# Will this change to a Trainium2 kernel pass its check?

The kernel runs 3 model parts in a row (fastc, vitl, phimoe) on the 8 cores of one Trainium2 chip. It is written with Tile and Bass and kept as a source tree under src/, which a build step joins into one file. The check builds it, runs it in the instruction-level simulator with the race detector on, and compares the outputs with a reference. The source before the change passes.

## The change

~~~diff
--- a/src/common/exchange.py
+++ b/src/common/exchange.py
@@ -1,5 +1,6 @@
 from contextlib import contextmanager
 from concourse import mybir
+from src.common.engines import whole
 from src.common.names import EVERYONE
 class Opened:
     def __init__(self, cc):
@@ -13,11 +14,12 @@
 def opened(m, outs, sends, stream=None):
     with m.tc.collective(replica_groups=EVERYONE, shared_outs=outs, sems=sends, stream=stream) as cc:
         yield Opened(cc)
-def everyone(m, moves, stream=None):
-    with opened(m, [out for out, *_ in moves], len(moves), stream) as cc:
+def aside(m, behind, *moves):
+    with opened(m, [out for out, *_ in moves], len(moves), "aside") as cc:
+        m.nc.gpsimd.keepalive_nop([m.nc.gpsimd.lower_ap(whole(t)) for t in behind])
         cc.send(*moves)
 def in_written_order(m):
-    return m.tc.manual_schedule(engines={mybir.EngineType.Pool})
+    return m.tc.manual_schedule(engines={mybir.EngineType.Pool, mybir.EngineType.SP})
 def to_all(out, src, pattern, **sizes):
     return out, src, "repeat", pattern, sizes or None
 def swap(out, src, pattern, **sizes):
--- a/src/fastc/attend.py
+++ b/src/fastc/attend.py
@@ -1,6 +1,6 @@
 from src.common.attention import Attention
 from src.common.engines import section
-from src.common.exchange import everyone, swap
+from src.common.exchange import swap
 from src.common.warm import keep_warm
 from src.fastc.config import GROUPS, HALO, OWN, ROWS, WINDOW
 from src.fastc.plan import ORDER, ROW_TILES
@@ -40,6 +40,6 @@
         done.act = [f.qT, f.rinv, m.const.half, *f.PT, *m.arena.pairs[2:]]
         done.dve = [f.part, f.top, f.rinv, f.mix_send, m.arena.pairs[0], m.arena.pairs[1], m.arena.pairs[3]]
         done.pool = [f.kT, f.rest, *f.PT]
-def to_owners(m, f):
-    everyone(m, [swap(f.mix_got[:, :, :].rearrange("p g (r c) -> p g r c", c=64), f.mix_send[:, :, :, :], "R p S g c -> S p g R c")])
+def to_owners(f):
+    return swap(f.mix_got[:, :, :].rearrange("p g (r c) -> p g r c", c=64), f.mix_send[:, :, :, :], "R p S g c -> S p g R c")
 
--- a/src/fastc/final.py
+++ b/src/fastc/final.py
@@ -1,5 +1,5 @@
 from src.common.engines import section
-from src.common.exchange import everyone, to_all
+from src.common.exchange import to_all
 from src.common.names import ALU
 from src.common.norms import normalize
 from src.fastc.config import EPS, GROUPS, HALO, OWN, ROWS
@@ -28,9 +28,9 @@
         done.act = [f.hT, m.arena.pairs[3]]
         done.dve = [f.x, f.y0, s.stats, s.mv, s.rstd, s.xn, f.hT, *f.bc.values(), v.bias, v.bv2, v.cols.cols, m.arena.pairs[1], m.arena.pairs[3]]
         done.pool = [s.rstd, s.mv, m.const.half]
-def to_next(m, f, v):
-    everyone(m, [to_all(v.c_all[:, :, :].rearrange("p k (r t) -> p k r t", t=OWN), f.hT[:, :, HALO : HALO + OWN], "R p k t -> S p k R t")])
-def to_rows(m, f, y0_all):
+def to_next(f, v):
+    return to_all(v.c_all[:, :, :].rearrange("p k (r t) -> p k r t", t=OWN), f.hT[:, :, HALO : HALO + OWN], "R p k t -> S p k R t")
+def to_rows(f, y0_all):
     rows = y0_all[:, :].rearrange("(r g p) f -> g r p f", g=2, p=80)
-    everyone(m, [to_all(rows[0], f.y0[HALO:ROWS, 0, :], "R p f -> S R p f"), to_all(rows[1], f.y0[0:80, 1, :], "R p f -> S R p f")], stream="rows")
+    return to_all(rows[0], f.y0[HALO:ROWS, 0, :], "R p f -> S R p f"), to_all(rows[1], f.y0[0:80, 1, :], "R p f -> S R p f")
 
--- a/src/fastc/qkv.py
+++ b/src/fastc/qkv.py
@@ -1,5 +1,5 @@
 from src.common.engines import Banks, section
-from src.common.exchange import in_written_order, opened, swap
+from src.common.exchange import swap
 from src.common.names import ACT, ALU
 from src.common.norms import normalize, turn
 from src.fastc.config import EPS, HALO, OWN, WINDOW
@@ -68,14 +68,10 @@
         act.did(nc.scalar.activation(out=f.rinv[:, 1:2], in_=m.const.half[0:84, 0:1], func=ACT.Exp))
         done.pe = [m.const.ones, f.rows, f.hT, f.wv, m.arena.pairs[2]]
         done.act = [f.va, f.vb, f.rinv, m.const.half, m.arena.pairs[2]]
-def to_heads(m, f):
-    with in_written_order(m):
-        with opened(m, [f.qT[0:64, :], f.kT[0:64, :]], 2) as cc:
-            queries_keys(m, f)
-            cc.send(swap(f.qT[0:64, HALO : HALO + 1280].rearrange("p (r t) -> p r t", t=OWN), f.qk[0:64, :, :], "R p S t -> S p R t"),
-                    swap(f.kT[0:64, :].rearrange("p (r t) -> p r t", t=OWN), f.qk[64:128, :, :], "R p S t -> S p R t"))
-        with opened(m, [f.V[:, :, 0:64]], 2, stream="values") as cc:
-            values(m, f)
-            cc.send(swap(f.V[:, 0:8, 0:64], f.va[:, :, :], "R p S c -> S p R c"),
-                    swap(f.V[:, 8:10, 0:64], f.vb[:, :, :], "R (j p) S c -> S (R p) j c", p=16))
+def to_heads(f):
+    return (swap(f.qT[0:64, HALO : HALO + 1280].rearrange("p (r t) -> p r t", t=OWN), f.qk[0:64, :, :], "R p S t -> S p R t"),
+            swap(f.kT[0:64, :].rearrange("p (r t) -> p r t", t=OWN), f.qk[64:128, :, :], "R p S t -> S p R t"))
+def values_to_heads(f):
+    return (swap(f.V[:, 0:8, 0:64], f.va[:, :, :], "R p S c -> S p R c"),
+            swap(f.V[:, 8:10, 0:64], f.vb[:, :, :], "R (j p) S c -> S (R p) j c", p=16))
 
--- a/src/phimoe/config.py
+++ b/src/phimoe/config.py
@@ -3,6 +3,6 @@
 EPS = 1e-6
 SCALE = 0.088388348
 COLS, IDENT32, MASK = 210496, 210944, 211456
-SMALL, X_ALL = 12288, 18432
-MIX_ALL, MIX_ORD, Y2, Y2_ALL, NORM = 34816, 35840, 36864, 43008, 47104
+SMALL, SMALL_END, X_ALL = 12288, 18432, 43008
+Y2_ALL, NORM, MIX_ALL, MIX_ORD, Y2 = 18432, 22528, 34816, 35840, 36864
 
--- a/src/phimoe/leave.py
+++ b/src/phimoe/leave.py
@@ -1,10 +1,9 @@
 from src.common.engines import section
-from src.common.exchange import everyone, to_all
+from src.common.exchange import to_all
 from src.common.names import ALU
 from src.phimoe.config import OWN, ROWS
 def leave(m, h):
     nc, pe, dve = m.nc, m.pe, m.dve
-    everyone(m, [to_all(h.mix_all[:, :, :], h.mix[:, :], "R p f -> S p R f")])
     with section(m, "ph_leave") as done:
         by_half = h.mix_all[:, :, :].rearrange("p (v a) (h b) -> p a v h b", a=2, b=OWN)
         for a in range(2):
@@ -19,5 +18,8 @@
         dve.did(nc.vector.tensor_tensor(h.y2[:, :], ps, xr, ALU.add))
         done.pe = [h.mixT, h.wo, m.arena.pairs[0]]
         done.dve = [h.mix_all, h.mixT, h.x_all, h.y2, m.arena.pairs[0]]
-    everyone(m, [to_all(h.y2_all[:, :].rearrange("p (r f) -> p r f", f=256), h.y2[:, :], "R p f -> S p R f")])
+def mix_to_all(h):
+    return to_all(h.mix_all[:, :, :], h.mix[:, :], "R p f -> S p R f")
+def y2_to_all(h):
+    return to_all(h.y2_all[:, :].rearrange("p (r f) -> p r f", f=256), h.y2[:, :], "R p f -> S p R f")
 
--- a/src/phimoe/qkv.py
+++ b/src/phimoe/qkv.py
@@ -1,10 +1,11 @@
-from src.common.exchange import everyone, to_all
+from src.common.exchange import to_all
 from src.common.names import ALU
 from src.common.norms import normalize
 from src.phimoe.config import EPS, OWN, ROWS
-def enter(m, v, h, y1_all):
-    everyone(m, [to_all(h.x_all[:, :, :], v.y1[96:128, :], "R p f -> S p R f")])
-    everyone(m, [to_all(y1_all[:, :].rearrange("(r p) f -> r p f", p=128), v.y1[:, :], "R p f -> S R p f")], stream="rows")
+def last_rows(v, h):
+    return to_all(h.x_all[:, :, :], v.y1[96:128, :], "R p f -> S p R f")
+def to_rows(v, y1_all):
+    return to_all(y1_all[:, :].rearrange("(r p) f -> r p f", p=128), v.y1[:, :], "R p f -> S R p f")
 def qkv(m, h):
     nc, pe, act, dve, s = m.nc, m.pe, m.act, m.dve, h.norm
     half = m.pid_dve & 1
--- a/src/phimoe/state.py
+++ b/src/phimoe/state.py
@@ -2,7 +2,7 @@
 from src.common.names import BF16, F32
 from src.common.norms import NormScratch
 from src.common.stream import RING, RING_AT, SLOT
-from src.phimoe.config import COLS, IDENT32, MASK, MIX_ALL, MIX_ORD, NORM, OWN, ROWS, SMALL, X_ALL, Y2, Y2_ALL
+from src.phimoe.config import COLS, IDENT32, MASK, MIX_ALL, MIX_ORD, NORM, OWN, ROWS, SMALL, SMALL_END, X_ALL, Y2, Y2_ALL
 class Phimoe:
     def __init__(self, m, stream):
         at, i = m.arena.at, m.ins
@@ -31,7 +31,7 @@
         self.PT_new = place("ph_PT_new", [OWN, 64], BF16)
         self.stats = place("ph_stats", [64, 8], F32)
         self.mix = place("ph_mix", [128, 64], BF16)
-        assert self.next <= X_ALL
+        assert self.next <= SMALL_END
         self.mix_all = at("ph_mix_all", [128, 8, 64], BF16, MIX_ALL)
         self.mixT = at("ph_mixT", [128, 16, ROWS], BF16, MIX_ORD)
         self.y2 = at("ph_y2", [ROWS, 256], BF16, Y2)
--- a/src/schedule.py
+++ b/src/schedule.py
@@ -1,57 +1,79 @@
+from src.common.exchange import aside, in_written_order, opened
 from src.common.names import BF16
 from src.common.stream import Stream
 from src.fastc import attend as fc_attend
 from src.fastc.conv import conv
 from src.fastc.ffn import ffn
 from src.fastc.final import final, to_next, to_rows
-from src.fastc.qkv import to_heads
+from src.fastc.qkv import queries_keys, to_heads, values, values_to_heads
 from src.fastc.start import Meanwhile, load_small, start
 from src.fastc.state import Fastc
 from src.phimoe import attend as ph_attend
-from src.phimoe.leave import leave
+from src.phimoe.leave import leave, mix_to_all, y2_to_all
 from src.phimoe.prepare import prepare
-from src.phimoe.qkv import enter as ph_enter
+from src.phimoe.qkv import last_rows
+from src.phimoe.qkv import to_rows as y1_to_rows
 from src.phimoe.state import Phimoe
 from src.vitl import attend as vl_attend
 from src.vitl.enter import enter
 from src.vitl.fold import Fold
 from src.vitl.mlp import mlp, project
 from src.vitl.state import Vitl
+def fastc(m, f, v, h, stream):
+    start(m, f, stream)
+    with opened(m, [f.qT[0:64, :], f.kT[0:64, :]], 2) as cc:
+        ffn(m, f, f.xin, "f1", f.f1up, f.f1down, Meanwhile(m, f), (0, 3))
+        queries_keys(m, f)
+        cc.send(*to_heads(f))
+    with opened(m, [f.V[:, :, 0:64]], 2, "values") as cc:
+        values(m, f)
+        cc.send(*values_to_heads(f))
+    stream.start(4, 5, 6, behind=(f.kT, f.V))
+    with opened(m, [f.mix_got[:, :, :]], 1) as cc:
+        fc_attend.attend(m, f)
+        cc.send(fc_attend.to_owners(f))
+    load_small(m, f, v, h)
+    stream.start(7, 8, 9, behind=(f.mix_got,))
+    with opened(m, [v.c_all[:, :, :]], 1) as cc:
+        conv(m, f)
+        stream.start(10, 11)
+        ffn(m, f, f.x, "f2", f.f2up, f.f2down, Fold(m, v), (0, 9))
+        final(m, f, v)
+        cc.send(to_next(f, v))
+def vitl(m, f, v, h, stream, y0_all):
+    prepare(m, v, h)
+    stream.start(12, 13, behind=(v.c_all,))
+    aside(m, (v.c_all,), *to_rows(f, y0_all))
+    with opened(m, [v.mix_got[:, :, :]], 1) as cc:
+        enter(m, v)
+        stream.start(14)
+        v.load_late(m, y0_all)
+        vl_attend.attend(m, v)
+        cc.send(vl_attend.to_owners(v))
+    m.nc.sync.dma_start(out=m.outs[0][:, :], in_=y0_all[:, :])
+    project(m, v)
+    with opened(m, [h.x_all[:, :, :]], 1) as cc:
+        stream.start(15)
+        mlp(m, v, h.norm)
+        cc.send(last_rows(v, h))
+    stream.start(16, 17)
+def phimoe(m, v, h, y1_all):
+    aside(m, (h.x_all,), y1_to_rows(v, y1_all))
+    m.nc.sync.dma_start(out=m.outs[1][:, :], in_=y1_all[:, :])
+    with opened(m, [h.mix_all[:, :, :]], 1) as cc:
+        ph_attend.attend(m, h)
+        cc.send(mix_to_all(h))
+    with opened(m, [h.y2_all[:, :]], 1) as cc:
+        leave(m, h)
+        cc.send(y2_to_all(h))
+    m.nc.sync.dma_start(out=m.outs[2][:, :], in_=h.y2_all[:, :])
 def run(m):
-    nc, outs = m.nc, m.outs
-    y0_all = nc.dram_tensor("y0_all", [1280, 512], BF16)
-    y1_all = nc.dram_tensor("y1_all", [1024, 1024], BF16)
+    y0_all = m.nc.dram_tensor("y0_all", [1280, 512], BF16)
+    y1_all = m.nc.dram_tensor("y1_all", [1024, 1024], BF16)
     stream = Stream(m)
     f, v, h = Fastc(m, stream), Vitl(m, stream), Phimoe(m, stream)
-    start(m, f, stream)
-    ffn(m, f, f.xin, "f1", f.f1up, f.f1down, Meanwhile(m, f), (0, 3))
-    to_heads(m, f)
-    stream.start(4, 5, 6, behind=(f.kT, f.V))
-    fc_attend.attend(m, f)
-    fc_attend.to_owners(m, f)
-    load_small(m, f, v, h)
-    stream.start(7, 8, 9, behind=(f.mix_got,))
-    conv(m, f)
-    stream.start(10, 11)
-    ffn(m, f, f.x, "f2", f.f2up, f.f2down, Fold(m, v), (0, 9))
-    final(m, f, v)
-    to_next(m, f, v)
-    prepare(m, v, h)
-    stream.start(12, 13, behind=(v.c_all,))
-    to_rows(m, f, y0_all)
-    enter(m, v)
-    stream.start(14)
-    v.load_late(m, y0_all)
-    nc.sync.dma_start(out=outs[0][:, :], in_=y0_all[:, :])
-    vl_attend.attend(m, v)
-    vl_attend.to_owners(m, v)
-    project(m, v)
-    stream.start(15)
-    mlp(m, v, h.norm)
-    stream.start(16, 17)
-    ph_enter(m, v, h, y1_all)
-    nc.sync.dma_start(out=outs[1][:, :], in_=y1_all[:, :])
-    ph_attend.attend(m, h)
-    leave(m, h)
-    nc.sync.dma_start(out=outs[2][:, :], in_=h.y2_all[:, :])
+    with in_written_order(m):
+        fastc(m, f, v, h, stream)
+        vitl(m, f, v, h, stream, y0_all)
+        phimoe(m, v, h, y1_all)
 
--- a/src/vitl/attend.py
+++ b/src/vitl/attend.py
@@ -1,6 +1,6 @@
 from src.common.attention import Attention
 from src.common.engines import section
-from src.common.exchange import everyone, swap
+from src.common.exchange import swap
 from src.common.names import ACT
 from src.vitl.plan import ORDER
 def items(m, v):
@@ -28,6 +28,6 @@
         done.pe = [v.qT, v.kT, v.V, v.top, m.const.minus, *v.PT, *m.arena.pairs]
         done.act = [v.qT, v.rinv, m.const.half, *v.PT, *m.arena.pairs[2:]]
         done.dve = [v.top, v.rinv, v.mix_send, m.arena.pairs[0], m.arena.pairs[1], m.arena.pairs[3]]
-def to_owners(m, v):
-    everyone(m, [swap(v.mix_got[:, :, :], v.mix_send[:, :, :, :].rearrange("p s h c -> p s (h c)"), "R p S f -> S p R f")])
+def to_owners(v):
+    return swap(v.mix_got[:, :, :], v.mix_send[:, :, :, :].rearrange("p s h c -> p s (h c)"), "R p S f -> S p R f")
 
~~~

## Review

The change rewrites src/schedule.py around long collective contexts, moves phimoe offsets in src/phimoe/config.py and adds aside in src/common/exchange.py. What does src/common/exchange.py hold before the change, and how does Opened.send issue the sends?

~~~text
$ cat -n src/common/exchange.py | sed -n '1,40p'
1	from contextlib import contextmanager
2	from concourse import mybir
3	from src.common.names import EVERYONE
4	class Opened:
5	    def __init__(self, cc):
6	        self.cc, self.sems = cc, iter(cc.sems)
7	    def send(self, *moves):
8	        for out, src, kind, pattern, sizes in moves:
9	            sem = next(self.sems)
10	            inc = self.cc.remote_dma_broadcast_einops(out, src, remote_sem=sem, sizes=sizes, **{kind: pattern})
11	            self.cc.wait_inc(sem, inc, acquire=[out])
12	@contextmanager
13	def opened(m, outs, sends, stream=None):
14	    with m.tc.collective(replica_groups=EVERYONE, shared_outs=outs, sems=sends, stream=stream) as cc:
15	        yield Opened(cc)
16	def everyone(m, moves, stream=None):
17	    with opened(m, [out for out, *_ in moves], len(moves), stream) as cc:
18	        cc.send(*moves)
19	def in_written_order(m):
20	    return m.tc.manual_schedule(engines={mybir.EngineType.Pool})
21	def to_all(out, src, pattern, **sizes):
22	    return out, src, "repeat", pattern, sizes or None
23	def swap(out, src, pattern, **sizes):
24	    return out, src, "rearrange", pattern, sizes or None
~~~

The lines show that send issues each broadcast and then a wait_inc that acquires the output. The addresses of the moved phimoe tiles still need their neighbours. Which tiles of src/ are placed in the arena, and at which offsets?

~~~text
$ grep -rnE '\bat\(|place\(|offset=|_AT\b|RING|SLOT' src
src/vitl/state.py:5:from src.common.stream import RING_AT, SLOT
src/vitl/state.py:13:        self.ba16 = at("vl_ba16", [128, 8], BF16, SMALL)
src/vitl/state.py:14:        self.bias = at("vl_bias", [128, 2], F32, SMALL + 32)
src/vitl/state.py:15:        self.bv = at("vl_bv", [1, 128], BF16, SMALL + 64)
src/vitl/state.py:16:        self.bv2 = at("vl_bv2", [1, 128], BF16, SMALL + 320)
src/vitl/state.py:17:        self.top = at("vl_top", [128, 16], BF16, COLS + 608)
src/vitl/state.py:18:        self.rinv = at("vl_rinv", [128, 4], F32, COLS + 640)
src/vitl/state.py:19:        self.c_all = at("vl_c_all", [128, 4, 1280], BF16, C_ALL)
src/vitl/state.py:20:        self.qT = at("vl_qT", [128, 2, 1024], BF16, QT)
src/vitl/state.py:21:        self.kT = at("vl_kT", [128, 2, 1024], BF16, KT)
src/vitl/state.py:22:        self.V = at("vl_V", [128, 8, 2, 66], BF16, V)
src/vitl/state.py:23:        self.PT = [at(f"vl_PT{j}", [128, 8, 256], BF16, PT + 4096 * j) for j in range(2)]
src/vitl/state.py:24:        self.mix_send = at("vl_mix_send", [128, 8, 2, 64], BF16, MIX_SEND)
src/vitl/state.py:25:        self.mix_got = at("vl_mix_got", [128, 8, 128], BF16, MIX_GOT)
src/vitl/state.py:26:        self.mixT = at("vl_mixT", [128, 8, 128], BF16, MIXT)
src/vitl/state.py:27:        self.xr = at("vl_xr", [128, 512], BF16, XR)
src/vitl/state.py:28:        self.b_o = at("vl_b_o", [1, 1024], BF16, B_O)
src/vitl/state.py:29:        self.b_down = at("vl_b_down", [128, 1024], BF16, B_DOWN)
src/vitl/state.py:30:        self.x = at("vl_x", [128, 1, 1024], F32, X1)
src/vitl/state.py:31:        self.xb = at("vl_xb", [128, 1024], F32, XB)
src/vitl/state.py:33:        self.hT = at("vl_hT", [128, 8, 128], BF16, HT)
src/vitl/state.py:34:        self.hid = at("vl_hid", [128, 32, 128], BF16, HID)
src/vitl/state.py:35:        self.y1 = at("vl_y1", [128, 1024], BF16, Y1)
src/vitl/state.py:36:        self.raw, self.folded = (stream.place(n, 6, b, k, 384) for n, b, k in (("vl_raw", 0, 8), ("vl_folded", 6144, 4)))
src/vitl/state.py:37:        self.low = at("vl_low", [128, 384], F32, RING_AT + 6 * SLOT + 9216)
src/common/arena.py:10:    def at(self, name, shape, dtype, offset):
src/common/arena.py:15:        return self.nc.alloc_sbuf_tensor_at(name, shape, dtype, offset=self.base + offset)
src/common/stream.py:3:SLOT = 16384
src/common/stream.py:4:RING = 8
src/common/stream.py:5:RING_AT = 61440
src/common/stream.py:13:        t = self.place(name, slot, inner, src.shape[0] // 128, src.shape[1])
src/common/stream.py:16:    def place(self, name, slot, inner, k, n):
src/common/stream.py:17:        return self.m.arena.at(name, [128, k, n], BF16, RING_AT + (slot % RING) * SLOT + inner)
src/common/consts.py:5:        self.ident = at("ident", [128, 128], BF16, offset)
src/common/consts.py:6:        self.minus = at("minus", [128, 128], BF16, offset + 256)
src/common/consts.py:7:        self.ones = at("ones", [128, 512], BF16, offset + 512)
src/common/consts.py:8:        self.half = at("half", [128, 8], F32, offset + 1536)
src/common/columns.py:11:        self.rows = m.arena.at(name + "_rows", [rows, 128], BF16, offset)
src/common/columns.py:12:        self.cols = m.arena.at(name + "_cols", [128, rows], F32, offset + 256)
src/common/attention.py:11:        for c in order.replace(" ", ""):
(108 lines in all)
~~~

The grep showed SLOT 16384, RING 8 and RING_AT 61440 in src/common/stream.py. On which engine does start issue its loads, and what does behind do?

~~~text
$ cat -n src/common/stream.py | sed -n '1,60p'
1	from src.common.engines import section, whole
2	from src.common.names import BF16
3	SLOT = 16384
4	RING = 8
5	RING_AT = 61440
6	def hold(m, tensors):
7	    if tensors:
8	        m.nc.sync.keepalive_nop([m.nc.sync.lower_ap(whole(t)) for t in tensors])
9	class Stream:
10	    def __init__(self, m):
11	        self.m, self.loads = m, {}
12	    def add(self, name, slot, inner, src):
13	        t = self.place(name, slot, inner, src.shape[0] // 128, src.shape[1])
14	        self.load(name, slot, t, [(t[:, :, :], src.rearrange("(k p) n -> p k n", p=128))])
15	        return t
16	    def place(self, name, slot, inner, k, n):
17	        return self.m.arena.at(name, [128, k, n], BF16, RING_AT + (slot % RING) * SLOT + inner)
18	    def load(self, name, slot, tensor, moves):
19	        self.loads.setdefault(slot, []).append((name, tensor, moves))
20	    def start(self, *slots, behind=()):
21	        with section(self.m, "load") as done:
22	            hold(self.m, behind)
23	            self.emit(done, *slots)
24	            next(iter(done.more.values())).extend(behind)
25	    def emit(self, done, *slots):
26	        for s in slots:
27	            for name, tensor, moves in self.loads.pop(s):
28	                sem = self.m.tc.alloc_semaphore("in_" + name)
29	                for out, src in moves:
30	                    self.m.nc.sync.dma_start(out=out, in_=src).then_inc(sem, 16)
31	                done.more[(sem, 16 * len(moves))] = [tensor]
~~~

Placements use named constants, such as C_ALL and MIXT, whose values are not yet shown. Hazard 1 is bytes that peers may now write early: x_all at 43008 to 59392 during vl_mlp. What offsets have C_ALL, X1, Y1, MIX_GOT and the rest?

~~~text
$ cat -n src/vitl/config.py | sed -n '1,12p'
1	TOKENS, WIDTH, HIDDEN, HEADS = 1024, 1024, 4096, 16
2	FIRST = 256
3	OWN = 128
4	EPS = 1e-5
5	SLOPE = 1.702
6	COLS, SMALL = 208896, 209920
7	PT, Y1, V, MIX_SEND, MIX_GOT, MIXT, XR, B_O, X1, QT, KT, C_ALL = (
8	    2048, 10240, 13952, 18432, 20480, 22528, 24576, 25600, 27648, 43008, 47104, 51200)
9	HID = 2048
10	XB, B_DOWN, NORM, HT = 31744, 35840, 37888, 40064 + 32
~~~

The vitl offsets C_ALL, X1, Y1 and MIX_GOT came from the same table. Hazard 2 is the receivers of fastc, qT, kT, mix_got, and the vitl c_all, opened before ffn, attend and conv. Where do the fastc tiles lie?

~~~text
$ cat -n src/fastc/state.py | sed -n '1,75p'
1	from src.common.columns import Columns
2	from src.common.names import BF16, F32
3	from src.common.norms import NormScratch
4	from src.fastc.config import BCAST, BROW, COLS, DIAG, GROUPS, HALO, HT, MASK, MIX, NORM, OWN, ROWS, S, TAPS, TRIG, WINDOW, X
5	KEYS_EARLY = ["g_f1", "b_f1", "b_f1up"]
6	KEYS = ["g_a", "b_a", "g_c", "b_c", "b_pw1", "g_dw", "b_dw", "g_f2", "b_f2", "b_f2up"]
7	ROW_KEYS = ["b_f1down", "b_v", "b_o", "b_pw1", "b_pw2", "b_f2down"]
8	class Fastc:
9	    def __init__(self, m, stream):
10	        at, i = m.arena.at, m.ins
11	        v = lambda k: i["fastc_" + k]
12	        self.early = Columns(m, "fc_early", [(k, v(k)) for k in KEYS_EARLY], COLS)
13	        self.late = Columns(m, "fc", [(k, v(k)) for k in KEYS], COLS + 384, spare=8)
14	        self.taps = Columns(m, "fc_taps", [("taps", v("taps").rearrange("j f -> (j f)"))], COLS + 1024)
15	        self.rows = at("fc_rows", [128, 2, 512], BF16, BROW)
16	        self.row_at = {k: (32 * (j % 4), j // 4) for j, k in enumerate(ROW_KEYS)}
17	        self.bc = {k: at("fc_bc_" + k, [ROWS, 512], BF16, BCAST + 1024 * j) for j, k in enumerate(["g_out", "b_out"])}
18	        self.x = at("fc_x", [ROWS, GROUPS, 512], F32, X)
19	        self.norm = NormScratch(m, "fc_n", ROWS, GROUPS, 512, NORM)
20	        self.hT = at("fc_hT", [128, 4, WINDOW], BF16, HT)
21	        self.diag = at("fc_diag", [128, 4, TAPS, 128], BF16, DIAG)
22	        self.angles = at("fc_angles", [80, 2, 2, 32], BF16, BCAST + 3072)
23	        self.trig = at("fc_trig", [80, 2, 2, 4, 32], BF16, BCAST + 2048)
24	        self.trigT = at("fc_trigT", [128, 2, OWN], BF16, TRIG)
25	        self.rot = at("fc_rot", [128, 128], BF16, TRIG + 640)
26	        self.mask = at("fc_mask", [128, 2], F32, MASK)
27	        self.xin = at("fc_xin", [ROWS, GROUPS, 512], BF16, S)
28	        self.hid = at("fc_hid", [128, 16, WINDOW], BF16, S + 2048)
29	        self.raw = at("fc_raw", [128, 8, OWN], BF16, S)
30	        self.straight = at("fc_straight", [128, 2, 2 * OWN], BF16, S + 2560)
31	        self.turned = at("fc_turned", [128, 2, 2 * OWN], BF16, S + 3840)
32	        self.wqk = at("fc_wqk", [128, 4, 8, 2, 64], BF16, S + 8192)
33	        self.qk = at("fc_qk", [128, 8, OWN], BF16, S + 16384)
34	        self.va = at("fc_va", [128, 8, 64], BF16, S + 18944)
35	        self.vb = at("fc_vb", [32, 8, 64], BF16, S + 19968)
36	        self.qT = at("fc_qT", [128, HALO + 1280 + HALO], BF16, S + 20992)
37	        self.kT = at("fc_kT", [128, 1280], BF16, S + 23584)
38	        self.V = at("fc_V", [128, 10, 66], BF16, S + 26144)
39	        self.rest = at("fc_rest", [128, 2, 128], BF16, S + 27488)
40	        self.PT = [at(f"fc_PT{j}", [128, 10 * WINDOW + 48], BF16, S + 3456 * j) for j in range(2)]
41	        self.part = at("fc_part", [128, 10, 2], F32, S + 28000)
42	        self.top = at("fc_top", [128, 10], BF16, S + 28096)
43	        self.rinv = at("fc_rinv", [ROWS, 4], F32, S + 28128)
44	        self.mix_send = at("fc_mix_send", [ROWS, 8, GROUPS, 64], BF16, MIX)
45	        self.mix_got = at("fc_mix_got", [ROWS, GROUPS, 512], BF16, MIX + 2048)
46	        self.gate = at("fc_gate", [128, 4, WINDOW], F32, S)
47	        self.u = at("fc_u", [128, 4, 224], BF16, S + 2688)
48	        self.y0 = at("fc_y0", [ROWS, GROUPS, 512], BF16, S + 8192)
49	        add = stream.add
50	        self.f1up = [add(f"f1up{j}", 0, 4096 * j, v("w_f1up")[:, 512 * j : 512 * j + 512]) for j in range(4)]
51	        self.f1down = [add("f1down", 1, 0, v("w_f1down"))]
52	        self.wq, self.wk, self.wv, self.wo = (add("fc_w" + c, 2, 4096 * j, v("w_" + c)) for j, c in enumerate("qkvo"))
53	        self.pw1, self.pw2 = add("pw1", 3, 0, v("w_pw1")), add("pw2", 3, 8192, v("w_pw2"))
54	        self.f2up = [add(f"f2up{j}", 4, 8192 * j, v("w_f2up")[:, 1024 * j : 1024 * j + 1024]) for j in range(2)]
55	        self.f2down = [add("f2down", 5, 0, v("w_f2down"))]
56	    def cols(self, key, k=0):
57	        return (self.early if key in KEYS_EARLY else self.late)(key, k)
58	    def qk_bias(self, h):
59	        c = self.late.n - 8 + h
60	        return self.late.cols[:, c : c + 1]
61	    def row(self, key):
62	        p, c = self.row_at[key]
63	        return self.rows[p : p + 1, c, :]
64	    def one(self, m, key, n=ROWS):
65	        p, _ = self.row_at[key]
66	        return m.const.ones[p : p + 1, 0:n]
~~~

The state file gives placements. Hazard 3 is h.norm, moved to 22528 while the vitl project and mlp sections use vitl tiles. Which tiles do vl_project and vl_mlp read and write, and when?

~~~text
$ cat -n src/vitl/mlp.py | sed -n '1,80p'
1	from src.common.engines import Banks, section
2	from src.common.names import ACT, ALU
3	from src.common.norms import normalize, turn
4	from src.common.warm import keep_warm
5	from src.vitl.config import EPS, SLOPE
6	def turn_mix(m, v):
7	    nc, ticks = m.nc, []
8	    for i, line in enumerate((m.act, m.dve)):
9	        ps = m.arena.bank16(6 + i)[:, 0:512]
10	        for j in range(4):
11	            t = nc.tensor.transpose(ps[:, 128 * j : 128 * j + 128], v.mix_got[:, 4 * i + j, :], m.const.ident[:, :])
12	        line.wait(m.pe.did(t))
13	        out = v.mixT[:, 4 * i : 4 * i + 4, :].rearrange("p k t -> p (k t)")
14	        ticks.append(line.did(nc.scalar.copy(out=out, in_=ps) if line is m.act else nc.vector.tensor_copy(out=out, in_=ps)))
15	    return ticks
16	def add_mix(m, v):
17	    nc, pe, dve = m.nc, m.pe, m.dve
18	    mixT, ready = turn_mix(m, v), []
19	    for c in range(2):
20	        ps, cols = m.arena.bank(4 + c), slice(512 * c, 512 * c + 512)
21	        nc.tensor.matmul(ps, lhsT=m.const.ones[0:1, 0:128], rhs=v.b_o[:, cols], start=True, stop=False)
22	        for k in range(8):
23	            pe.wait(mixT[k // 4])
24	            last = nc.tensor.matmul(ps, lhsT=v.mixT[:, k, :], rhs=v.wo[:, k, cols], start=False, stop=k == 7)
25	        dve.wait(pe.did(last))
26	        ready.append(dve.did(nc.vector.tensor_tensor(v.x[:, 0, cols], ps, v.xr[:, :], ALU.add)))
27	    return ready
28	def project(m, v):
29	    nc, pool, s = m.nc, m.pool, v.norm
30	    with section(m, "vl_project") as done:
31	        keep_warm(m, 12)
32	        ready = add_mix(m, v)
33	        xn = normalize(m, v.x, s, EPS, [ready])
34	        b = v.cols.at["b_up"]
35	        pool.did(nc.gpsimd.tensor_scalar(v.cols.cols[:, b : b + 32], v.cols.cols[:, b : b + 32], SLOPE, None, ALU.mult))
36	        pool.wait(ready[1])
37	        pool.did(nc.gpsimd.tensor_tensor(v.xb[:, :], v.x[:, 0, :], v.b_down[:, :], ALU.add))
38	        turn(m, s, v.hT, (6, 7), xn, lambda k: v.cols("g_m", k), lambda k: v.cols("b_m", k), warm=(9,))
39	        done.pe = [v.mix_got, m.const.ident, m.const.ones, v.b_o, v.mixT, v.wo, s.xn, m.arena.pairs[0], m.arena.pairs[2], m.arena.pairs[3]]
40	        done.act = [v.mixT, v.hT, v.cols.cols, m.arena.pairs[3]]
41	        done.dve = [v.mixT, v.hT, v.cols.cols, v.x, v.xr, s.stats, s.mv, s.rstd, s.xn, m.arena.pairs[2], m.arena.pairs[3]]
42	        done.pool = [s.rstd, s.mv, m.const.half, v.cols.cols, v.x, v.xb, v.b_down]
43	def mlp(m, v, next_norm):
44	    nc, pe, act, dve = m.nc, m.pe, m.act, m.dve
45	    with section(m, "vl_mlp") as done:
46	        next_norm.clear(m)
47	        banks, hid = Banks(m, (0, 1, 2, 3)), []
48	        for t in range(32):
49	            b = banks.take()
50	            ps = m.arena.bank(b)[:, 0:128]
51	            for k in range(8):
52	                last = nc.tensor.matmul(ps, lhsT=v.up[t // 8][:, k, t % 8 * 128 : t % 8 * 128 + 128], rhs=v.hT[:, k, :], start=k == 0, stop=k == 7)
53	            act.wait(pe.did(last))
54	            if t % 8 == 7 and t < 24:
55	                done.more[pe.now()] = [v.up[t // 8]]
56	            hid.append(act.did(nc.scalar.activation(out=v.hid[:, t, :], in_=ps, func=ACT.Silu, scale=SLOPE, bias=v.cols("b_up", t))))
57	            banks.give(b, hid[t])
58	        for t in range(32):
59	            pe.wait(hid[t])
60	            for c in range(2):
61	                last = nc.tensor.matmul(m.arena.bank(4 + c), lhsT=v.hid[:, t, :], rhs=v.down[t // 8][:, t % 8, 512 * c : 512 * c + 512], start=t == 0, stop=t == 31)
62	        act.did(nc.scalar.activation(out=v.rinv[:, 0:1], in_=m.const.half[:, 0:1], func=ACT.Exp))
63	        dve.wait(pe.did(last))
64	        for c in range(2):
65	            cols = slice(512 * c, 512 * c + 512)
66	            dve.did(nc.vector.scalar_tensor_tensor(v.y1[:, cols], m.arena.bank(4 + c), 1 / SLOPE, v.xb[:, cols], ALU.mult, ALU.add))
67	        done.pe = [v.up[3], *v.down, v.hT, v.hid, *m.arena.pairs[0:3]]
68	        done.act = [v.hid, v.rinv, m.const.half, v.cols.cols, m.arena.pairs[0], m.arena.pairs[1]]
69	        done.dve = [v.y1, v.xb, m.arena.pairs[2]]
70	        done.pool = [next_norm.mv]
~~~

The size of the norm scratch decides how far the moved h.norm reaches from 22528. What are the tiles and sizes of NormScratch, and which engines touch them?

~~~text
$ cat -n src/common/norms.py | sed -n '1,50p'
1	from src.common.names import ACT, ALU, BF16, F32
2	from src.common.warm import keep_warm
3	class NormScratch:
4	    def __init__(self, m, name, rows, groups, width, offset):
5	        self.rows, self.groups, self.width = rows, groups, width
6	        self.parts = max(1, width // 512)
7	        n = groups * self.parts * 6 * 4
8	        self.stats = m.arena.at(name + "_stats", [rows, groups, self.parts, 6], F32, offset)
9	        offset += (n + 31) // 32 * 32
10	        self.mv = m.arena.at(name + "_mv", [128, groups, 2], F32, offset)
11	        self.rstd = m.arena.at(name + "_rstd", [128, groups], F32, offset + 32)
12	        self.xn = m.arena.at(name + "_xn", [rows, groups, width], BF16, offset + 64)
13	    def clear(self, m):
14	        return m.pool.did(m.nc.gpsimd.memset(self.mv[:, :, :], 1.0))
15	def normalize(m, x, s, eps, ready=(None, None)):
16	    nc, dve, pool = m.nc, m.dve, m.pool
17	    w = s.width // s.parts
18	    var = []
19	    for g in range(s.groups):
20	        for c in range(s.parts):
21	            dve.wait(ready[g][c] if isinstance(ready[g], list) else ready[g])
22	            t = dve.did(nc.vector.bn_stats(out=s.stats[:, g, c, :], in_=x[:, g, c * w : (c + 1) * w]))
23	        dve.wait(t)
24	        dve.wait(dve.did(nc.vector.bn_aggr(out=s.mv[0 : s.rows, g, :], in_=s.stats[:, g, :, :])))
25	        var.append(dve.did(nc.vector.tensor_scalar(s.mv[0 : s.rows, g, 1:2], s.mv[0 : s.rows, g, 1:2], eps, None, ALU.add)))
26	    root = []
27	    for g in range(s.groups):
28	        pool.wait(var[g])
29	        root.append(pool.did(nc.gpsimd.tensor_tensor(s.rstd[:, g : g + 1], s.mv[:, g, 1:2], m.const.half[:, 0:1], ALU.pow)))
30	    out = []
31	    for g in range(s.groups):
32	        dve.wait(root[g])
33	        out.append(dve.did(nc.vector.tensor_scalar(s.xn[:, g, :], x[:, g, :], s.mv[0 : s.rows, g, 0:1], s.rstd[0 : s.rows, g : g + 1], ALU.subtract, ALU.mult)))
34	    return out
35	def turn(m, s, out, banks, xn, gain=None, bias=None, func=ACT.Identity, warm=(0, 0)):
36	    nc, pe = m.nc, m.pe
37	    n = s.groups * s.rows
38	    per = s.width // 256
39	    assert per * n <= 1024
40	    turned = {}
41	    for g in range(s.groups):
42	        keep_warm(m, warm[g])
43	        pe.wait(xn[g])
44	        for i, b in enumerate(banks):
45	            for j in range(per):
46	                k = i * per + j
47	                to = m.arena.bank16(b)[:, j * n + g * s.rows : j * n + (g + 1) * s.rows]
48	                last = nc.tensor.transpose(to, s.xn[:, g, k * 128 : (k + 1) * 128], m.const.ident[0 : s.rows, 0 : s.rows])
49	            turned[i] = pe.did(last)
50	    ticks = []
~~~

Hazard 3: h.norm starts at 22528, xn spans 22656 to 24704, and of h.norm mlp touches mv alone; hid, hT, xb and y1, which it also uses, lie elsewhere. Which values have S, X, HT, MIX, NORM, BCAST and DIAG in fastc?

~~~text
$ cat -n src/fastc/config.py | sed -n '1,20p'
1	TOKENS, WIDTH, HIDDEN, HEADS = 1280, 512, 2048, 8
2	OWN, HALO = 160, 4
3	ROWS, GROUPS = 84, 2
4	WINDOW = ROWS * GROUPS
5	EPS = 1e-5
6	TAPS = 9
7	COLS, BROW, BCAST, X, MIX, NORM, HT, DIAG, TRIG, MASK, S = 2048, 4096, 6144, 9856, 13952, 18048, 20224, 21568, 30784, 32704, 32768
~~~

The fastc offsets in src/fastc/state.py lines 12 to 48 come with that table. Hazard 2 holds for the conv section, whose accesses now follow the ready signal for c_all. Which tiles does conv touch?

~~~text
$ cat -n src/fastc/conv.py | sed -n '1,80p'
1	from src.common.engines import Banks, section
2	from src.common.names import ACT, ALU
3	from src.common.norms import normalize, turn
4	from src.common.warm import keep_warm
5	from src.fastc.config import EPS, GROUPS, HALO, ROWS, TAPS, WINDOW
6	def project(m, f, key, w, hT):
7	    nc, pe, dve, out = m.nc, m.pe, m.dve, []
8	    for g in range(GROUPS):
9	        ps = m.arena.bank(4 + g)[0:ROWS, :]
10	        nc.tensor.matmul(ps, lhsT=f.one(m, key), rhs=f.row(key), start=True, stop=False)
11	        for k in range(4):
12	            pe.wait(hT[k // 2])
13	            last = nc.tensor.matmul(ps, lhsT=f.hT[:, k, g * ROWS : (g + 1) * ROWS], rhs=w[:, k, :], start=False, stop=k == 3)
14	        dve.wait(pe.did(last))
15	        out.append(dve.did(nc.vector.tensor_tensor(f.x[:, g, :], ps, f.x[:, g, :], ALU.add)))
16	    return out
17	def turn_mix(m, f):
18	    nc, pe, act, dve = m.nc, m.pe, m.act, m.dve
19	    ticks = []
20	    for i, line in enumerate((act, dve)):
21	        for j in range(2):
22	            for g in range(GROUPS):
23	                c = j * WINDOW + g * ROWS
24	                k = 2 * i + j
25	                t = nc.tensor.transpose(m.arena.bank16(6 + i)[:, c : c + ROWS], f.mix_got[:, g, k * 128 : (k + 1) * 128], m.const.ident[0:ROWS, 0:ROWS])
26	        line.wait(pe.did(t))
27	        out, src = f.hT[:, 2 * i : 2 * i + 2, :].rearrange("p k t -> p (k t)"), m.arena.bank16(6 + i)[:, 0 : 2 * WINDOW]
28	        ticks.append(line.did(nc.scalar.copy(out=out, in_=src) if line is act else nc.vector.tensor_copy(out=out, in_=src)))
29	    return ticks
30	def gated(m, f, hT):
31	    nc, pe, act, dve, pool = m.nc, m.pe, m.act, m.dve, m.pool
32	    gates, values = Banks(m, (0, 1)), Banks(m, (2, 3))
33	    for t in range(4):
34	        b = gates.take()
35	        ps = m.arena.bank(b)[:, 0:WINDOW]
36	        for k in range(4):
37	            pe.wait(hT[k // 2])
38	            last = nc.tensor.matmul(ps, lhsT=f.pw1[:, k, 512 + t * 128 : 640 + t * 128], rhs=f.hT[:, k, :], start=k == 0, stop=k == 3)
39	        act.wait(pe.did(last))
40	        gate = act.did(nc.scalar.activation(out=f.gate[:, t, :], in_=ps, func=ACT.Tanh, scale=0.5, bias=f.cols("b_pw1", 4 + t)))
41	        gates.give(b, gate)
42	        b = values.take()
43	        ps = m.arena.bank(b)[:, 0:WINDOW]
44	        nc.tensor.matmul(ps, lhsT=f.row("b_pw1")[:, t * 128 : t * 128 + 128], rhs=f.one(m, "b_pw1", WINDOW), start=True, stop=False)
45	        for k in range(4):
46	            last = nc.tensor.matmul(ps, lhsT=f.pw1[:, k, t * 128 : t * 128 + 128], rhs=f.hT[:, k, :], start=False, stop=k == 3)
47	        dve.wait(pe.did(last), gate)
48	        made = dve.did(nc.vector.scalar_tensor_tensor(f.u[:, t, HALO : HALO + WINDOW], f.gate[:, t, :], 1.0, ps, ALU.add, ALU.mult))
49	        values.give(b, made)
50	    dve.wait(made)
51	    for side, c in ((0, HALO), (1, WINDOW)):
52	        made = dve.did(nc.vector.tensor_scalar(f.u[:, :, c : c + HALO], f.u[:, :, c : c + HALO], f.mask[:, side : side + 1], None, ALU.mult))
53	    return made
54	def conv(m, f):
55	    nc, pe, act, dve, pool, s = m.nc, m.pe, m.act, m.dve, m.pool, f.norm
56	    with section(m, "conv") as done:
57	        for c in (slice(0, HALO), slice(HALO + WINDOW, 224)):
58	            zero = pool.did(nc.gpsimd.memset(f.u[:, :, c], 0.0))
59	        keep_warm(m, 12)
60	        x = project(m, f, "b_o", f.wo, turn_mix(m, f))
61	        done.more[m.pe.now()] = [f.wo]
62	        xn = normalize(m, f.x, s, EPS, x)
63	        hT = turn(m, s, f.hT, (6, 7), xn, lambda k: f.cols("g_c", k), lambda k: f.cols("b_c", k), warm=(4, 5))
64	        pe.wait(gated(m, f, hT), zero)
65	        conved = []
66	        for g in range(GROUPS):
67	            for t in range(4):
68	                ps = m.arena.bank(4 + g)[:, t * 128 : t * 128 + 128]
69	                for j in range(TAPS):
70	                    c = g * ROWS + j
71	                    last = nc.tensor.matmul(ps, lhsT=f.u[:, t, c : c + 128], rhs=f.diag[:, t, j, :], start=j == 0, stop=j == TAPS - 1)
72	            conved.append(pe.did(last))
73	        xn = normalize(m, m.arena.pairs[2][0:ROWS, :, :], s, EPS, conved)
74	        hT = turn(m, s, f.hT, (6, 7), xn, lambda k: f.cols("g_dw", k), lambda k: f.cols("b_dw", k), ACT.Silu, warm=(0, 6))
75	        pe.wait(xn[1])
76	        project(m, f, "b_pw2", f.pw2, hT)
77	        done.pe = [f.mix_got, m.const.ident, m.const.ones, f.rows, f.hT, s.xn, f.pw1, f.u, f.diag, f.pw2, *m.arena.pairs]
78	        done.act = [f.hT, f.gate, f.late.cols, m.arena.pairs[0], m.arena.pairs[3]]
79	        done.dve = [f.x, s.stats, s.mv, s.rstd, s.xn, f.hT, f.late.cols, f.gate, f.u, f.mask, *m.arena.pairs[1:]]
80	        done.pool = [s.rstd, s.mv, m.const.half, f.u]
~~~

Conv was one side; ffn f2 and its extra work are another. Which tiles does ffn touch in the c_all context?

~~~text
$ cat -n src/fastc/ffn.py | sed -n '1,60p'
1	from src.common.engines import Banks, section
2	from src.common.names import ACT, ALU
3	from src.common.norms import normalize, turn
4	from src.fastc.config import EPS, GROUPS, HIDDEN, ROWS, WINDOW
5	def ffn(m, f, x, tag, up, down, meanwhile, warm):
6	    nc, pe, act, dve, s = m.nc, m.pe, m.act, m.dve, f.norm
7	    cols, rows = HIDDEN // len(up), 16 // len(down)
8	    key = "b_" + tag + "down"
9	    with section(m, "ffn_" + tag) as done:
10	        xn = normalize(m, x, s, EPS)
11	        meanwhile.before()
12	        hT = turn(m, s, f.hT, (6, 7), xn, lambda k: f.cols("g_" + tag, k), lambda k: f.cols("b_" + tag, k), warm=warm)
13	        meanwhile.emit()
14	        banks, hid = Banks(m, (0, 1, 2, 3)), []
15	        for t in range(16):
16	            b = banks.take()
17	            ps, w, c = m.arena.bank(b)[:, 0:WINDOW], up[t * 128 // cols], t * 128 % cols
18	            for k in range(4):
19	                pe.wait(hT[k // 2])
20	                last = nc.tensor.matmul(ps, lhsT=w[:, k, c : c + 128], rhs=f.hT[:, k, :], start=k == 0, stop=k == 3)
21	            act.wait(pe.did(last))
22	            hid.append(act.did(nc.scalar.activation(out=f.hid[:, t, :], in_=ps, func=ACT.Silu, bias=f.cols(f"b_{tag}up", t))))
23	            banks.give(b, hid[t])
24	        for g in range(GROUPS):
25	            ps = m.arena.bank(4 + g)[0:ROWS, :]
26	            nc.tensor.matmul(ps, lhsT=f.one(m, key), rhs=f.row(key), start=True, stop=False)
27	            for k in range(16):
28	                pe.wait(hid[k])
29	                last = nc.tensor.matmul(ps, lhsT=f.hid[:, k, g * ROWS : (g + 1) * ROWS], rhs=down[k // rows][:, k % rows, :], start=False, stop=k == 15)
30	            dve.wait(pe.did(last))
31	            dve.did(nc.vector.scalar_tensor_tensor(f.x[:, g, :], ps, 0.5, x[:, g, :], ALU.mult, ALU.add))
32	        cols = (f.early if tag == "f1" else f.late).cols
33	        done.pe = [*up, *down, f.rows, m.const.ident, m.const.ones, f.hid, f.hT, s.xn, *m.arena.pairs]
34	        done.act = [cols, m.arena.pairs[0], m.arena.pairs[1], m.arena.pairs[3], f.hT, f.hid]
35	        done.dve = [f.x, s.stats, s.mv, s.rstd, s.xn, f.hT, cols, m.arena.pairs[2], m.arena.pairs[3]] + [x] * (x is not f.x)
36	        done.pool = [s.rstd, s.mv, m.const.half]
37	        meanwhile.last(done)
~~~

Conv and ffn list no tile in 51200 to 61440. The final section also runs inside that context, the last one in it. What do final and its scratch tiles touch, and could any lie in 51200 to 61440?

~~~text
$ cat -n src/fastc/final.py | sed -n '1,37p'
1	from src.common.engines import section
2	from src.common.exchange import everyone, to_all
3	from src.common.names import ALU
4	from src.common.norms import normalize
5	from src.fastc.config import EPS, GROUPS, HALO, OWN, ROWS
6	from src.vitl.fold import fold_bias
7	def final(m, f, v):
8	    nc, pe, act, dve, pool, s = m.nc, m.pe, m.act, m.dve, m.pool, f.norm
9	    with section(m, "final") as done:
10	        xn = normalize(m, f.x, s, EPS)
11	        made = []
12	        for g in range(GROUPS):
13	            dve.wait(xn[g])
14	            dve.wait(dve.did(nc.vector.tensor_tensor(f.x[:, g, :], s.xn[:, g, :], f.bc["g_out"][:, :], ALU.mult)))
15	            made.append(dve.did(nc.vector.tensor_tensor(f.y0[:, g, :], f.x[:, g, :], f.bc["b_out"][:, :], ALU.add)))
16	        fold_bias(m, v)
17	        xn = normalize(m, f.y0, s, EPS, made)
18	        for i, line in enumerate((act, dve)):
19	            for g in range(GROUPS):
20	                pe.wait(xn[g])
21	                for j in range(2):
22	                    c, k = j * 2 * ROWS + g * ROWS, 2 * i + j
23	                    t = nc.tensor.transpose(m.arena.bank16(6 + i)[:, c : c + ROWS], s.xn[:, g, k * 128 : (k + 1) * 128], m.const.ident[0:ROWS, 0:ROWS])
24	            line.wait(pe.did(t))
25	            out, src = f.hT[:, 2 * i : 2 * i + 2, :].rearrange("p k t -> p (k t)"), m.arena.bank16(6 + i)[:, 0 : 4 * ROWS]
26	            line.did(nc.scalar.copy(out=out, in_=src) if line is act else nc.vector.tensor_copy(out=out, in_=src))
27	        done.pe = [s.xn, m.const.ident, m.const.ones, v.raw, v.ba16, v.bv, m.arena.pairs[1], m.arena.pairs[3]]
28	        done.act = [f.hT, m.arena.pairs[3]]
29	        done.dve = [f.x, f.y0, s.stats, s.mv, s.rstd, s.xn, f.hT, *f.bc.values(), v.bias, v.bv2, v.cols.cols, m.arena.pairs[1], m.arena.pairs[3]]
30	        done.pool = [s.rstd, s.mv, m.const.half]
31	def to_next(m, f, v):
32	    everyone(m, [to_all(v.c_all[:, :, :].rearrange("p k (r t) -> p k r t", t=OWN), f.hT[:, :, HALO : HALO + OWN], "R p k t -> S p k R t")])
33	def to_rows(m, f, y0_all):
34	    rows = y0_all[:, :].rearrange("(r g p) f -> g r p f", g=2, p=80)
35	    everyone(m, [to_all(rows[0], f.y0[HALO:ROWS, 0, :], "R p f -> S R p f"), to_all(rows[1], f.y0[0:80, 1, :], "R p f -> S R p f")], stream="rows")
~~~

Final is one side; Fold runs inside ffn f2 with the c_all context open. Which tiles does src/vitl/fold.py read and write?

~~~text
$ cat -n src/vitl/fold.py | sed -n '1,60p'
1	from src.common.names import ALU
2	class Fold:
3	    def __init__(self, m, v):
4	        self.m, self.v = m, v
5	    def before(self):
6	        self.cols = self.v.cols.turn(self.m, 5, line=self.m.act)
7	    def emit(self):
8	        m, v, nc, dve, pool, c = self.m, self.v, self.m.nc, self.m.dve, self.m.pool, self.v.cols
9	        t = self.cols
10	        for k in range(4):
11	            dve.wait(t)
12	            dve.wait(dve.did(nc.vector.tensor_scalar(v.low[:, :], v.raw[:, k, :], c("g_a", k), None, ALU.mult)))
13	            t = dve.did(nc.vector.scalar_tensor_tensor(v.folded[:, k, :], v.raw[:, 4 + k, :], c("g_a", 4 + k), v.low[:, :], ALU.mult, ALU.add))
14	        a = c.at["b_a"]
15	        dve.did(nc.vector.tensor_copy(out=v.ba16[:, :], in_=c.cols[:, a : a + 8]))
16	        g = nc.gpsimd
17	        pool.did(g.memset(v.qT[:, :, :], 0.0))
18	        pool.did(g.tensor_scalar(v.kT[:, :, :], m.const.ones[:, 0:1].unsqueeze(2).to_broadcast([128, 2, 1024]), m.const.ident[:, 64:65], None, ALU.mult))
19	        pool.did(g.memset(v.V[:, :, :, 64:65], 1.0))
20	    def last(self, done):
21	        v = self.v
22	        done.pe += [v.cols.rows]
23	        done.act += [v.cols.cols, self.m.arena.pairs[2]]
24	        done.dve += [v.low, v.raw, v.folded, v.cols.cols, v.ba16]
25	        done.pool += [v.qT, v.kT, v.V, self.m.const.ones, self.m.const.ident]
26	def fold_bias(m, v):
27	    nc, pe, dve, c = m.nc, m.pe, m.dve, v.cols
28	    ps = m.arena.bank(2)
29	    for j in range(2):
30	        for k in range(8):
31	            t = nc.tensor.matmul(ps[:, j : j + 1], lhsT=v.raw[:, k, 128 * j : 128 * j + 128], rhs=v.ba16[:, k : k + 1], start=k == 0, stop=k == 7)
32	    dve.wait(pe.did(t))
33	    a = c.at["b_q"]
34	    dve.did(nc.vector.tensor_tensor(v.bias[:, :], ps[:, 0:2], c.cols[:, a : a + 2], ALU.add))
35	    ps = m.arena.bank(3)[0:1, 0:128]
36	    for k in range(8):
37	        nc.tensor.matmul(ps, lhsT=v.ba16[:, k : k + 1], rhs=v.raw[:, k, 256:384], start=k == 0, stop=False)
38	    dve.wait(pe.did(nc.tensor.matmul(ps, lhsT=m.const.ones[0:1, 0:1], rhs=v.bv[:, :], start=False, stop=True)))
39	    dve.did(nc.vector.tensor_copy(out=v.bv2[:, :], in_=ps))
~~~

Fold writes vitl qT and kT, which end at 51200, where c_all starts. One risk still open is how the library treats Pool and SP under manual_schedule. Does the check accept the changed kernel?

## Verdict

1. The change opens the collectives, except those of aside, before the work that fills their sources, fixes Pool and SP to written order, moves y0 and y1 rows to a stream aside, and moves x_all, h.norm and y2_all.
2. Before, most receivers opened after their producer. Now local work between ready signal and send must avoid the receiver.
3. c_all, 51200 to 61440: conv lists gate, u, hT and norm tiles; hid ends at 40192; y0 ends at 43008; Fold writes vitl qT and kT, which end at 51200. No overlap.
4. vitl mix_got, 20480 to 22528: V ends at 16064, mix_send at 20480, xr starts at 24576. f.hT ends at 21568 and overlaps, but its accesses precede the opening, so the wait is likely Tile's on shared_outs.
5. x_all, 43008 to 59392: mlp uses hid, hT (ends 42144), xb, y1, and h.norm.mv at 22592. mixT, 22528 to 24576, was read in the earlier section vl_project.
6. y2_all, 18432 to 22528, ends where h.norm starts; mix_all, 34816 to 35840, shares bytes with xb, last read in mlp, before mix_all opens.
7. Deadlock: the keepalive in aside waits for c_all or x_all, whose sends stand earlier on Pool of each core. SP waits for kT, mix_got, c_all and y0_all only after their sends in written order.
8. Open: internals of manual_schedule and of slot reuse were not read; prepare was not read. A failure there is possible but less likely.

Forecast: passes.

## The check

~~~text
tile_stack_fastc_vitl_phimoe.py: 35 modules, 1361 lines
Relative error of output 0 in the simulator: 4.113e-03
Relative error of output 1 in the simulator: 4.798e-03
Relative error of output 2 in the simulator: 5.650e-03
1 passed
~~~

## What the pass rests on

The changed kernel passed, as forecast; prepare and the manual schedule were left unread. The layout of x_all against xb is the candidate for the decisive choice. Which lines of tile.py use shared_outs or barrier_signals, where a ready signal is tied to the buffers?

~~~text
$ grep -rnE 'shared_outs|barrier_signals|ready signal' lib/concourse/tile.py
(library or docs, not printed)
~~~

The tile.py search is to show how the ready signal is tied to buffers. Which constants place x_all, y2_all and the phimoe norm in the changed src/, so that the edit can copy the lines whole?

~~~text
$ grep -rnE 'X_ALL|Y2_ALL|SMALL_END' src/phimoe
src/phimoe/config.py:6:SMALL, SMALL_END, X_ALL = 12288, 18432, 43008
src/phimoe/config.py:7:Y2_ALL, NORM, MIX_ALL, MIX_ORD, Y2 = 18432, 22528, 34816, 35840, 36864
src/phimoe/state.py:5:from src.phimoe.config import COLS, IDENT32, MASK, MIX_ALL, MIX_ORD, NORM, OWN, ROWS, SMALL, SMALL_END, X_ALL, Y2, Y2_ALL
src/phimoe/state.py:16:        self.x_all = at("ph_x_all", [ROWS, 8, 1024], BF16, X_ALL)
src/phimoe/state.py:34:        assert self.next <= SMALL_END
src/phimoe/state.py:35:        self.mix_all = at("ph_mix_all", [128, 8, 64], BF16, MIX_ALL)
src/phimoe/state.py:38:        self.y2_all = at("ph_y2_all", [ROWS, 2048], BF16, Y2_ALL)
~~~

The search pointed to lib/concourse/tile.py lines 2422 to 2518 for the opening of a collective and its ready signals. Is a ready signal recorded as a write of shared_outs, which would decide the kind of message when a tile is still read after it?

~~~text
$ cat -n lib/concourse/tile.py | sed -n '2420,2499p'
(library or docs, not printed)
~~~

How the ready signal records shared_outs is asked of the lines of tile.py just before. Where do lib/ sources print the message with the words potentially conflicting with, and at what stage?

~~~text
$ grep -rnE 'potentially conflicting|last written (by|through)' lib/concourse
(library or docs, not printed)
~~~

In these lines the first ready signal takes shared_outs in its release, except on HBM pairs. Does the new place of x_all, 43008 to 59392, carry the safety of opening it before vl_mlp, if the old layout is put back alone?

The ready signal for h.x_all now precedes vl_mlp, so a peer may write x_all while this core is still in that section. This is safe because x_all lies at 43008 to 59392, clear of the tiles that vl_mlp uses. With the old layout it lies at 18432 to 34816 and shares 31744 to 34816 with v.xb, which DVE reads at the end of vl_mlp. No wait orders that read with a faster peer's write, so the race detector should report a data race.

~~~diff
--- a/src/phimoe/config.py
+++ b/src/phimoe/config.py
@@ -3,6 +3,6 @@
 EPS = 1e-6
 SCALE = 0.088388348
 COLS, IDENT32, MASK = 210496, 210944, 211456
-SMALL, SMALL_END, X_ALL = 12288, 18432, 43008
-Y2_ALL, NORM, MIX_ALL, MIX_ORD, Y2 = 18432, 22528, 34816, 35840, 36864
+SMALL, SMALL_END, X_ALL = 12288, 18432, 18432
+Y2_ALL, NORM, MIX_ALL, MIX_ORD, Y2 = 43008, 47104, 34816, 35840, 36864
 
~~~

Data race: the build accepts the kernel, and in the run the race detector reports a peer's write into x_all against the DVE read of v.xb in vl_mlp, on bytes from 31744.

~~~text
tile_stack_fastc_vitl_phimoe.py: 35 modules, 1361 lines
E   concourse.bass_interp.WorkerRaceCondition: Worker process crashed during simulation: 1 (exit code 1), 2 (exit code 1), 3 (exit code 1), 4 (exit code 1), 5 (exit code 1), 6 (exit code 1), 8 (exit code 1)
E   Worker 1 raised bass_rust.RaceCondition: Multi-core race on timed_kernel/ph_x_all_209: prior op issued by core 0, current op issued by core 6 (detected on core 0)
E   WRITE(timed_kernel/ph_x_all_209) without proper synchronization with prior op READ(timed_kernel/vl_xb_181) which is core 0 DVE instruction #266, but this WRITE is only synchronized with core 0 DVE instructions through #265.
E   Prior Instruction I-3152 : DVE TensorScalarPtr wait:S[DMAHOSTGEN1_88]>=64 out=[dt.bfloat16@timed_kernel/vl_y1_188_set:[[1024, 128], [1, 512]]] in=[dt.float32@banks45_set:[[1024, 128], [1, 512]], 0.5875440658049353, dt.float32@timed_kernel/vl_xb_181_set:[[1024, 128], [1, 512]]] op0=AluOpType.mult reverse0=False op1=AluOpType.add reverse1=False apply_transpose=False is_tensor_scalar_addr=False is_scalar_tensor_tensor=True is_tensor_tensor_scan=False negate_second_output=False  update:S[did_dve]++1 layer=timed_kernel
E   Current Instruction I-3161 :  PL RemoteDMABroadcastHostgenTriggerAnt wait:S[monotonic_255]>=R[Pool_monotonic_255_cnt] out=[dt.bfloat16@timed_kernel/ph_x_all_209_set:[[8192, 32], [1, 8192]]] in=[dt.bfloat16@timed_kernel/vl_y1_188_set+98304:[[1024, 32], [1, 1024]]] contiguous_bytes=2048 remote_sem=124 remote_sem_name=collective_1_88 local_sem_update=SyncUpdate(sync_type='semaphore', id=156, ant_name='DMAHOSTGEN0_88', update_mode='sem-add-imm', update_value=16, update_reg=None) src_stride_d=0 src_stride_i=262144 src_stride_j=0 dst_stride_s=2048 dst_stride_i=262144 dst_stride_j=0 dim_i=32 dim_j=1 dst_shared=False cce=0 cce_dtype=0 replica_group_size=8 port_peer_only=False  layer=timed_kernel
E   Prior READ AP: PhysicalAccessPattern(ap=[[1024, 128], [1, 512]], offset=0, dtype=dt.float32, dynamic_ap_info=None, memref='timed_kernel/vl_xb_181', memsetref='timed_kernel/vl_xb_181_set', shape_register=None, bass_ap=None)
E   Current WRITE AP: PhysicalAccessPattern(ap=[[8192, 32], [1, 1024]], offset=6144, dtype=dt.bfloat16, dynamic_ap_info=None, memref='timed_kernel/ph_x_all_209', memsetref='timed_kernel/ph_x_all_209_set', shape_register=None, bass_ap=None)
E   Shadow view of prior READ:1790
E   Shadow view of current WRITE:1794
E   Prior Instruction Traceback:
E     File "test_sim_stack_fastc_vitl_phimoe.py", line 1161, in test_tile_stack_fastc_vitl_phimoe
E       _rtest()
E     File "test_sim_stack_fastc_vitl_phimoe.py", line 867, in test_tile_stack_fastc_vitl_phimoe
E       _ret = tile_stack_fastc_vitl_phimoe_kernel(tc, ins, outs)
E     File "src/main.py:12, in tile_stack_fastc_vitl_phimoe_kernel
E       schedule__run(common_machine__Machine(tc, ins, outs))
E     File "src/schedule.py:77, in schedule__run
E       schedule__vitl(m, f, v, h, stream, y0_all)
E     File "src/schedule.py:57, in schedule__vitl
E       vitl_mlp__mlp(m, v, h.norm)
E     File "src/vitl/mlp.py:66, in vitl_mlp__mlp
E       dve.did(nc.vector.scalar_tensor_tensor(v.y1[:, cols], m.arena.bank(4 + c), 1 / vitl_config__SLOPE, v.xb[:, cols], common_names__ALU.mult, common_names__ALU.add))
E   Current Instruction Traceback:
E     File "test_sim_stack_fastc_vitl_phimoe.py", line 1161, in test_tile_stack_fastc_vitl_phimoe
E       _rtest()
E     File "test_sim_stack_fastc_vitl_phimoe.py", line 867, in test_tile_stack_fastc_vitl_phimoe
E       _ret = tile_stack_fastc_vitl_phimoe_kernel(tc, ins, outs)
E     File "src/main.py:12, in tile_stack_fastc_vitl_phimoe_kernel
E       schedule__run(common_machine__Machine(tc, ins, outs))
E     File "src/schedule.py:77, in schedule__run
E       schedule__vitl(m, f, v, h, stream, y0_all)
E     File "src/schedule.py:58, in schedule__vitl
E       cc.send(phimoe_qkv__last_rows(v, h))
E     File "src/common/exchange.py:11, in send
E       inc = self.cc.remote_dma_broadcast_einops(out, src, remote_sem=sem, sizes=sizes, **{kind: pattern})
E     File "concourse/tile.py", line 989, in remote_dma_broadcast_einops
E     File "concourse/bass.py", line 830, in remote_dma_broadcast_einops
E   (The other workers' errors are in this exception's `raised`, and on stderr.)
1 failed
~~~

## Why

In src/schedule.py the changed kernel opens the collective for h.x_all before vl_mlp, and src/phimoe/config.py moves x_all to 43008 to 59392, clear of v.xb at 31744 to 35840. With the old phimoe layout put back, x_all at 18432 to 34816, the run failed with RaceCondition: the broadcast issued by core 6 wrote ph_x_all without synchronization with core 0's DVE read of vl_xb in src/vitl/mlp.py. That edit also moved y2_all and h.norm, but the message names x_all and xb. The runs do not isolate the other early openings, the written order of Pool and SP, or aside.

In these runs, x_all sharing bytes with xb passed when its collective opened after vl_mlp and raced when it opened before; opened before, it passed when it lay apart from xb.

Read before the verdict: src/common/exchange.py:1-40, src/common/stream.py:1-60, src/vitl/config.py:1-12, src/fastc/state.py:1-75, src/vitl/mlp.py:1-80, src/common/norms.py:1-50, src/fastc/config.py:1-20, src/fastc/conv.py:1-80, src/fastc/ffn.py:1-60, src/fastc/final.py:1-37, src/vitl/fold.py:1-60.
